# Will this change to a Trainium2 kernel pass its check?

The kernel runs 3 model parts in a row (tinystar, lstm, stablelm) on the 8 cores of one Trainium2 chip. It is written with Tile and Bass and kept as a source tree under src/, which a build step joins into one file. The check builds it, runs it in the instruction-level simulator with the race detector on, and compares the outputs with a reference. The source before the change passes.

## The change

~~~diff
--- a/src/duet.py
+++ b/src/duet.py
@@ -67,16 +67,17 @@
     def pieces(self):
         low, high = (0, 1), (2, 3)
         return (
-            (self.second_drive, self.by_step(2), self.by_step(3), self.own_inputs(0), self.turn(2), self.late(3), self.drive(1, low), self.turn(2)),
-            (self.drive(1, high), self.by_step(4), self.by_step(5), self.own_inputs(1), self.columns, self.late(3), self.drive(2, low),
+            (self.late(3), self.second_drive, self.by_step(2), self.by_step(3), self.own_inputs(0), self.turn(2), self.drive(1, low),
+             self.turn(2)),
+            (self.late(3), self.drive(1, high), self.by_step(4), self.by_step(5), self.own_inputs(1), self.columns, self.drive(2, low),
              self.turn(4)),
-            (self.product(0), self.drive(2, (2,)), self.first_rows, self.by_step(6), self.turn(3), self.late(3), self.drive(2, (3,)),
+            (self.late(3), self.product(0), self.drive(2, (2,)), self.first_rows, self.by_step(6), self.turn(3), self.drive(2, (3,)),
              self.turned_rows(0), self.turn(2), self.warm(4)),
-            (self.statistics, self.turn(1), self.late(3), self.own_inputs(2), self.drive(3, range(4), (0,))),
-            (self.by_step(7), self.turn(2), self.late(3), self.own_inputs(3), self.own_columns, self.qkv(0), self.drive(3, range(4), (1,)),
-             self.turn(2)),
-            (self.turn(4), self.late(4), self.qkv(1), self.turn(1), self.rotate, self.qkv(2), self.turn(1)),
-            (self.product(1), self.queries, self.decode.prepare, self.late(4), self.turn(4), self.scores(0), self.turned_rows(1),
+            (self.late(3), self.statistics, self.turn(1), self.own_inputs(2), self.drive(3, range(4), (0,))),
+            (self.late(3), self.by_step(7), self.turn(2), self.own_inputs(3), self.own_columns, self.qkv(0), self.drive(3, range(4),
+             (1,)), self.turn(2)),
+            (self.late(4), self.turn(4), self.qkv(1), self.turn(1), self.rotate, self.qkv(2), self.turn(1)),
+            (self.late(4), self.product(1), self.queries, self.decode.prepare, self.turn(4), self.scores(0), self.turned_rows(1),
              self.scores(1), self.rows(0)),
             (self.late(4), self.product(2), self.rows(1), self.exp, self.turn(4), self.scores(2), self.weigh(0), self.weigh(1),
              self.turned_rows(2), self.scores(3), self.rows(2, 3), self.spread(0), self.spread(1)),
~~~

## Review

The change moves self.late(3) and self.late(4) to the front of seven rows of pieces in src/duet.py. This look opens the top of that file: what do late, turn and by_step do?

~~~text
$ cat -n src/duet.py | sed -n '1,80p'
1	from src.common import norm
2	from src.common.order import Section
3	from src.common.types import Act
4	from src.common.warm import warm
5	from src.lstm import cell, project, start, steps
6	from src.lstm.config import EARLY
7	from src.stablelm import attend, heads, load, output
8	class Duet:
9	    def __init__(self, lanes, arena, c, ls, sl, keys, stream, exchange, ins, vectors):
10	        self.lanes, self.arena, self.c, self.ls, self.sl, self.stream, self.exchange = lanes, arena, c, ls, sl, stream, exchange
11	        self.keys, self.decode = keys, attend.Decode(lanes.nc, arena, c, sl)
12	        self.own, self.vectors, self.ins = lanes.dma(), vectors, ins
13	    def turn(self, n):
14	        return lambda s: self.keys.turn(s, n)
15	    def pump(self, n):
16	        return lambda s: self.stream.pump(s, n)
17	    def late(self, n):
18	        def piece(s):
19	            s.sp.wait(s.dve, s.dve.n)
20	            self.stream.pump(s, n)
21	        return piece
22	    def drive(self, i, quarters, step=(0, 1)):
23	        return lambda s: cell.drive(s, self.arena, self.c, self.ls, i, quarters, step)
24	    def second_drive(self, s):
25	        s.pe.wait(s.dve, s.dve.n)
26	        self.drive(0, range(4), (1,))(s)
27	    def columns(self, s):
28	        load.columns(s, self.arena, self.c, self.sl, 4)
29	    def warm(self, n):
30	        def piece(s):
31	            warm(s, self.arena, 5, self.c.ident[:], self.ls.w_back[:, 0, :], n)
32	            s.done(s.pe, self.c.ident)
33	        return piece
34	    def by_step(self, n):
35	        return lambda s: s.give(("inputs", n // 2, n % 2), s.dve, cell.by_step(s, s.dve, self.ls, n // 2, n % 2))
36	    def own_inputs(self, i):
37	        def piece(s):
38	            s.sp.wait(s.dve, s.dve.n)
39	            project.own_columns(s, self.c, self.ls, i, self.own)
40	        return piece
41	    def product(self, i):
42	        return lambda s: project.product(s, self.arena, self.c, self.ls, i, 7)
43	    def turned_rows(self, i):
44	        return lambda s: project.turned(s, self.arena, self.c, self.ls, i, 7)
45	    def first_rows(self, s):
46	        project.first_rows(s, self.arena, self.c, self.ls, 6)
47	    def statistics(self, s):
48	        heads.statistics(s, self.sl)
49	    def own_columns(self, s):
50	        load.own_input(s, self.c, self.sl, self.own)
51	    def qkv(self, part):
52	        return lambda s: heads.project(s, self.arena, self.c, self.sl, part)
53	    def rotate(self, s):
54	        heads.rotate(s, self.sl)
55	    def queries(self, s):
56	        heads.spread(s, self.arena, self.c, self.sl, self.decode)
57	    def scores(self, g):
58	        return lambda s: self.decode.scores(s, g)
59	    def rows(self, *groups):
60	        return lambda s: self.decode.rows(s, *groups)
61	    def exp(self, s):
62	        self.c.table(s, Act.Exp)
63	    def weigh(self, g):
64	        return lambda s: self.decode.weigh(s, g)
65	    def spread(self, g):
66	        return lambda s: self.decode.spread(s, g)
67	    def pieces(self):
68	        low, high = (0, 1), (2, 3)
69	        return (
70	            (self.second_drive, self.by_step(2), self.by_step(3), self.own_inputs(0), self.turn(2), self.late(3), self.drive(1, low), self.turn(2)),
71	            (self.drive(1, high), self.by_step(4), self.by_step(5), self.own_inputs(1), self.columns, self.late(3), self.drive(2, low),
72	             self.turn(4)),
73	            (self.product(0), self.drive(2, (2,)), self.first_rows, self.by_step(6), self.turn(3), self.late(3), self.drive(2, (3,)),
74	             self.turned_rows(0), self.turn(2), self.warm(4)),
75	            (self.statistics, self.turn(1), self.late(3), self.own_inputs(2), self.drive(3, range(4), (0,))),
76	            (self.by_step(7), self.turn(2), self.late(3), self.own_inputs(3), self.own_columns, self.qkv(0), self.drive(3, range(4), (1,)),
77	             self.turn(2)),
78	            (self.turn(4), self.late(4), self.qkv(1), self.turn(1), self.rotate, self.qkv(2), self.turn(1)),
79	            (self.product(1), self.queries, self.decode.prepare, self.late(4), self.turn(4), self.scores(0), self.turned_rows(1),
80	             self.scores(1), self.rows(0)),
~~~

The first range showed late as a wait of s.sp on s.dve followed by stream.pump; turn(n) calls keys.turn. In five of the seven rows the change moves the pump ahead of a turn, so the pump may reuse memory that turn has yet to read. This look asks where pump, turn and the classes behind stream and keys are defined and called in src/.

~~~text
$ grep -rnE 'pump|def turn|\.turn\(|Stream|Keys|Duet\(' src
src/duet.py:13:    def turn(self, n):
src/duet.py:14:        return lambda s: self.keys.turn(s, n)
src/duet.py:15:    def pump(self, n):
src/duet.py:16:        return lambda s: self.stream.pump(s, n)
src/duet.py:20:            self.stream.pump(s, n)
src/duet.py:43:    def turned_rows(self, i):
src/duet.py:70:            (self.second_drive, self.by_step(2), self.by_step(3), self.own_inputs(0), self.turn(2), self.late(3), self.drive(1, low), self.turn(2)),
src/duet.py:72:             self.turn(4)),
src/duet.py:73:            (self.product(0), self.drive(2, (2,)), self.first_rows, self.by_step(6), self.turn(3), self.late(3), self.drive(2, (3,)),
src/duet.py:74:             self.turned_rows(0), self.turn(2), self.warm(4)),
src/duet.py:75:            (self.statistics, self.turn(1), self.late(3), self.own_inputs(2), self.drive(3, range(4), (0,))),
src/duet.py:76:            (self.by_step(7), self.turn(2), self.late(3), self.own_inputs(3), self.own_columns, self.qkv(0), self.drive(3, range(4), (1,)),
src/duet.py:77:             self.turn(2)),
src/duet.py:78:            (self.turn(4), self.late(4), self.qkv(1), self.turn(1), self.rotate, self.qkv(2), self.turn(1)),
src/duet.py:79:            (self.product(1), self.queries, self.decode.prepare, self.late(4), self.turn(4), self.scores(0), self.turned_rows(1),
src/duet.py:81:            (self.late(4), self.product(2), self.rows(1), self.exp, self.turn(4), self.scores(2), self.weigh(0), self.weigh(1),
src/duet.py:101:            self.stream.pump(s, 2)
src/duet.py:123:            self.stream.pump(s, len(self.stream.loads) - self.stream.sent)
src/tinystar/start.py:23:    n = moves.turn(s, c, ps, [p.mask[:, j * P:(j + 1) * P] for j in range(2)])
src/tinystar/start.py:34:        stream.pump(s, 2)
src/tinystar/project.py:11:        n = norm.turn(s, c, 6 + h, ps, [p.xn[:, k::KT] for k in range(3 * h, 3 * h + 3)], ready)
src/tinystar/project.py:64:        stream.pump(s, loads)
src/tinystar/ffn.py:55:        stream.pump(s, loads[0])
src/tinystar/ffn.py:67:        stream.pump(s, loads[1])
src/tinystar/ffn.py:77:        stream.pump(s, loads[2])
src/tinystar/attend.py:31:        n = moves.turn(s, self.c, ps, [p.vrow[high, j, :] for j in range(JT)], high)
src/tinystar/attend.py:66:    def turn(self, g, unit):
src/tinystar/attend.py:133:        stream.pump(s, loads)
src/tinystar/attend.py:154:                a.turn(g, unit)
src/schedule.py:5:from src.common.stream import RING, Stream
src/schedule.py:13:from src.stablelm.keys import Keys
src/schedule.py:36:    stream = Stream(lanes)
src/schedule.py:42:    keys, vectors = Keys(sl), lanes.dma()
src/schedule.py:47:        Duet(lanes, arena, c, ls, sl, keys, stream, exchange, ins, vectors).run(outputs)
src/common/norm.py:20:def turn(s, c, bank, ps, tiles, ready):
src/common/norm.py:23:    return moves.turn(s, c, ps, tiles)
src/common/moves.py:2:def turn(s, c, out, tiles, rows=slice(0, P)):
src/common/stream.py:26:class Stream:
src/common/stream.py:33:    def pump(self, s, n=1):
src/lstm/start.py:5:def turned(s, arena, c, p, ready):
(52 lines in all)
~~~

pump and the class Stream are defined in src/common/stream.py, and src/schedule.py builds Stream and Keys. This look asks what pump waits for, which ring it fills and which signals it uses.

~~~text
$ cat -n src/common/stream.py | sed -n '1,80p'
1	RING = 10
2	class Load:
3	    def __init__(self, tensor, *copies, run=None):
4	        self.tensor, self.copies, self.names, self.run = tensor, copies, [tensor.name], run
5	    def over(self, *tensors):
6	        self.names += [t.name for t in tensors]
7	        return self
8	class Slots:
9	    def __init__(self, tensors):
10	        self.tensors, self.put, self.got = tensors, 0, 0
11	    def free(self, s, *tensors):
12	        s.hand(s.pe, *tensors)
13	        for t in tensors:
14	            s.give(t.name, s.pe)
15	    def load(self, view):
16	        self.put += 1
17	        t = self.tensors[(self.put - 1) % len(self.tensors)]
18	        return Load(t, (t[:], view), run=1536)
19	    def halves(self, low, high):
20	        load = self.load(low)
21	        half = load.tensor.shape[0] // 2
22	        return Load(load.tensor, (load.tensor[0:half], low), (load.tensor[half:], high), run=1536)
23	    def take(self):
24	        self.got += 1
25	        return self.tensors[(self.got - 1) % len(self.tensors)]
26	class Stream:
27	    def __init__(self, lanes):
28	        self.lanes = lanes
29	        self.rings = [lanes.dma() for i in range(RING)]
30	        self.loads, self.sent = [], 0
31	    def add(self, loads):
32	        self.loads += loads
33	    def pump(self, s, n=1):
34	        for load in self.loads[self.sent:self.sent + n]:
35	            lane = self.rings[self.sent % RING]
36	            s.sp.wait(lane, lane.n)
37	            s.claim(s.sp, *load.names)
38	            for out, in_ in load.copies:
39	                s.load(lane, out, in_, run=load.run)
40	            s.hand(lane, load.tensor)
41	            s.arrivals.setdefault(load.tensor.name, []).append((lane, lane.n))
42	            self.sent += 1
~~~

Keys is imported in src/schedule.py from src.stablelm.keys. This look asks what turn reads, which tiles it frees and who writes its output.

~~~text
$ cat -n src/stablelm/keys.py | sed -n '1,70p'
1	from src.common.types import F32
2	from src.stablelm.config import CHUNK
3	BLOCK = 4
4	class Keys:
5	    def __init__(self, p):
6	        self.p, self.next = p, 0
7	    def turn(self, s, n):
8	        for q in range(self.next, self.next + n):
9	            i, at = q * BLOCK // CHUNK, q * BLOCK % CHUNK
10	            raw, keys = self.p.raw[i], self.p.keys[i]
11	            s.arrived(s.dve, raw)
12	            s.dve.wait_self()
13	            src = raw[:, at:at + BLOCK, :].rearrange("p b n -> p (b n)").bitcast(F32)
14	            out = keys[:, at:at + BLOCK].rearrange("p b n t -> p (b n t)").bitcast(F32)
15	            s.give(("turned", keys.name), s.dve, s.dve.mark(s.lanes.nc.vector.transpose(out, src)))
16	            s.done(s.dve, raw, keys)
17	        self.next += n
~~~

The grep showed that src/schedule.py builds the stream at line 36 and the keys at line 42. This look asks which loads are queued and in what order.

~~~text
$ cat -n src/schedule.py | sed -n '1,80p'
1	from src.common.arena import Arena
2	from src.common.consts import Consts
3	from src.common.exchange import Exchange
4	from src.common.order import Lanes
5	from src.common.stream import RING, Stream
6	from src.duet import Duet
7	from src.outputs import Outputs
8	from src.lstm import load as lstm_load
9	from src.lstm import start as lstm_start
10	from src.lstm.config import STEPS
11	from src.lstm.plan import Plan as LstmPlan
12	from src.stablelm import load as stablelm_load
13	from src.stablelm.keys import Keys
14	from src.stablelm.plan import Plan as StablelmPlan
15	from src.tinystar import layers as tinystar
16	from src.tinystar import load as tinystar_load
17	from src.tinystar.plan import Plan as TinystarPlan
18	SENDS = 2 + STEPS + STEPS + 1 + 1 + STEPS // 2 + 2 + 2
19	DMAS = RING + 4
20	def all_loads(ins, c, ts, ls, sl):
21	    first, second = tinystar_load.loads(ins, ts, 0), tinystar_load.loads(ins, ts, 1)
22	    keys = stablelm_load.cache(sl.raw, ins["stablelm_k_past"])
23	    values = stablelm_load.cache(sl.values, ins["stablelm_v_past"])
24	    w_q, w_k, w_v, w_o = stablelm_load.weights(ins, sl)
25	    slots = ts.slots.tensors
26	    for i, load in enumerate(values[12:]):
27	        load.over(sl.keys[i])
28	    w_back, w_in, h0a, h0b, c0, *rest = lstm_load.loads(ins, c, ls)
29	    start = [c0.over(slots[6]), h0a.over(slots[0]), h0b.over(slots[1]), *rest]
30	    heads = [*(half.over(slots[0]) for half in w_q), *(half.over(slots[1]) for half in w_k)]
31	    return [*first, *second[:9], w_back, w_in, *second[9:], *keys[:4], *start, *heads, *keys[4:], *w_v, *values, *w_o]
32	def run(tc, ins, outs):
33	    nc = tc.nc
34	    arena, lanes = Arena(nc), Lanes(tc, DMAS)
35	    ts, ls, sl = TinystarPlan(arena), LstmPlan(arena), StablelmPlan(arena)
36	    stream = Stream(lanes)
37	    def first(s, c):
38	        tinystar_load.first(s, ins, c, ts, lanes.dma())
39	    c = Consts(lanes, arena, first)
40	    outputs = Outputs(nc, outs, c.pid)
41	    stream.add(all_loads(ins, c, ts, ls, sl))
42	    keys, vectors = Keys(sl), lanes.dma()
43	    buffers = [*(t[:] for t in (*ts.kvall, *ls.xt, *ls.state, sl.x, *sl.mixall, *sl.y2all)), *outputs.buffers()]
44	    with Exchange(tc, SENDS, buffers) as exchange:
45	        hand_over = lambda s, ready: lstm_start.turned(s, arena, c, ls, ready)
46	        tinystar.run(lanes, arena, c, ts, stream, exchange, ins, vectors, ls.y0, hand_over)
47	        Duet(lanes, arena, c, ls, sl, keys, stream, exchange, ins, vectors).run(outputs)
~~~

pump waits on its ring lane, claims load.names, loads, hands the tensor on and records an arrival; Keys.turn calls arrived and done on DVE, and src/schedule.py line 27 adds the name of a tile of sl.keys to each load of values[12:]. src/schedule.py imports Lanes from src/common/order.py. This look asks how lanes, marks and waits count.

~~~text
$ cat -n src/common/order.py | sed -n '1,80p'
1	class Lane:
2	    def __init__(self, engine, sem):
3	        self.engine, self.sem, self.n, self.seen = engine, sem, 0, {}
4	    def mark(self, inst, by=1):
5	        inst.then_inc(self.sem, by)
6	        self.n += by
7	        return self.n
8	    def wait(self, other, n):
9	        if n > self.seen.get(other, 0):
10	            self.engine.wait_ge(other.sem, n)
11	            self.seen[other] = n
12	    def wait_self(self):
13	        self.wait(self, self.n)
14	class Lanes:
15	    def __init__(self, tc, dmas):
16	        nc = tc.nc
17	        self.tc, self.nc = tc, nc
18	        self.spare = [tc.alloc_semaphore(f"dma{i}") for i in range(dmas)]
19	        self.pe = Lane(nc.tensor, tc.alloc_semaphore("lane_pe"))
20	        self.act = Lane(nc.scalar, tc.alloc_semaphore("lane_act"))
21	        self.dve = Lane(nc.vector, tc.alloc_semaphore("lane_dve"))
22	        self.pool = Lane(nc.gpsimd, tc.alloc_semaphore("lane_pool"))
23	        self.sp = Lane(nc.sync, None)
24	        self.dmas = []
25	    def dma(self):
26	        lane = Lane(None, self.spare.pop(0))
27	        self.dmas.append(lane)
28	        return lane
29	class Section:
30	    def __init__(self, lanes, name):
31	        self.lanes, self.name, self.keys, self.credits, self.arrivals = lanes, name, {}, {}, {}
32	        self.ends, self.hands, self.banks = {}, [], {}
33	        self.pe, self.act, self.dve, self.pool, self.sp = lanes.pe, lanes.act, lanes.dve, lanes.pool, lanes.sp
34	    def _all(self):
35	        return [self.pe, self.act, self.dve, self.pool, self.sp, *self.lanes.dmas]
36	    def __enter__(self):
37	        for lane in self._all():
38	            lane.n, lane.seen = 0, {}
39	        self.guard = self.lanes.tc.tile_critical(name=self.name, done=self.keys)
40	        self.guard.__enter__()
41	        return self
42	    def done(self, lane, *tensors):
43	        self.banks.update({(lane, t.name): (lane.n, t) for t in tensors if t.name.startswith("banks")})
44	        self.ends.setdefault(lane, {}).update((t.name, t) for t in tensors if not t.name.startswith("banks"))
45	    def hand(self, lane, *tensors, skip=0):
46	        self.hands.append((lane, lane.n + skip, tensors))
47	    def early(self, lane, *tensors):
48	        lane.engine.clobber_nop([lane.engine.lower_ap(t[:]) for t in tensors])
49	    def give(self, what, lane, n=None):
50	        self.credits.setdefault(what, []).append((lane, lane.n if n is None else n))
51	    def claim(self, lane, *what):
52	        for one in what:
53	            for other, n in self.credits.pop(one, ()):
54	                lane.wait(other, n)
55	    def arrived(self, lane, tensor):
56	        for dma, n in self.arrivals.get(tensor.name, ()):
57	            lane.wait(dma, n)
58	    def load(self, lane, out, in_, *tensors, engine=None, run=None):
59	        cap = {"max_dma_last_dim": run} if run else {}
60	        n = lane.mark((engine or self.lanes.nc.sync).dma_start(out=out, in_=in_, **cap), 16)
61	        if tensors:
62	            self.done(lane, *tensors)
63	        return n
64	    def __exit__(self, *args):
65	        if args[0] is None:
66	            for (lane, _), (n, bank) in self.banks.items():
67	                self.keys.setdefault((lane.sem, n), []).append(bank[:])
68	            for lane, n, tensors in self.hands:
69	                self.keys.setdefault((lane.sem, min(n, lane.n)), []).extend(t[:] for t in tensors)
70	            for lane in self._all():
71	                if lane.n:
72	                    self.keys.setdefault((lane.sem, lane.n), []).extend(t[:] for t in self.ends.get(lane, {}).values())
73	        return self.guard.__exit__(*args)
~~~

Section.claim makes a lane wait on credits given so far in program order, and claims see only credits of that Section. Hazard one is a pumped load over memory last read by a piece now after late. src/schedule.py builds StablelmPlan from src.stablelm.plan. This look asks how raw, keys, values and the weight tiles are placed and which bytes they share.

~~~text
$ cat -n src/stablelm/plan.py | sed -n '1,80p'
1	from src.common.types import BF16, F32, P
2	from src.stablelm.config import BATCH, CHUNK, GROUPS, HALF, HEADS, KT, OWN, PER, ROT, RUN
3	KB = 1024
4	VALUES = (("ring", 18 * KB), ("ring", 27 * KB), ("ring", 36 * KB), ("ring", 45 * KB), ("raw", 0), ("ring", 0), ("keys", 0), ("keys", 8 * KB))
5	class Plan:
6	    def __init__(self, arena):
7	        const = arena.region("const", skip=14 * KB + 512)
8	        self.rows = const.take("sl_rows", [2 * KT, P], BF16)
9	        self.vec = const.take("sl_vec", [P, 2 * KT], F32)
10	        self.bias = const.take("sl_bias", [1, 3 * OWN], BF16)
11	        self.cs16 = const.take("sl_cs16", [P, 4, ROT], BF16)
12	        self.cs = const.take("sl_cs", [P, 4, ROT], F32)
13	        self.stack = const.take("sl_stack", [P, OWN // HEADS], BF16)
14	        self.place = const.take("sl_place", [P, PER], F32)
15	        self.quarter = const.take("sl_quarter", [P, GROUPS], F32)
16	        self.w = [arena.region("ring", skip=skip * KB).take(f"sl_w{n}", [P, KT, OWN], BF16) for n, skip in (("q", 0), ("k", 9), ("v", 54))]
17	        self.w_o = arena.region("ring", skip=9 * KB).take("sl_w_o", [P, KT, OWN], BF16)
18	        keys = arena.region("keys")
19	        self.keys = [keys.take(f"sl_k{i}", [P, CHUNK, P, 2], BF16) for i in range(BATCH // CHUNK)]
20	        keys = arena.region("keys", skip=P)
21	        self.raw = [keys.take(f"sl_raw{i}", [P, CHUNK, RUN], BF16) for i in range(BATCH // CHUNK)]
22	        places = [(name, skip + at) for name, skip in VALUES for at in (0, 4 * KB)]
23	        self.values = [arena.region(name, skip=skip).take(f"sl_v{i}", [P, CHUNK, RUN], BF16) for i, (name, skip) in enumerate(places)]
24	        early = arena.region("act")
25	        self.x = early.take("sl_x", [P, 8, P], BF16)
26	        self.xown = early.take("sl_xown", [P, OWN], BF16)
27	        self.st = early.take("sl_st", [P, 2, 6], F32)
28	        self.mv = early.take("sl_mv", [P, 2], F32)
29	        self.rstd = early.take("sl_rstd", [P, 1], F32)
30	        self.stat = early.take("sl_stat", [P, 8, GROUPS], F32)
31	        early = arena.region("act", skip=3 * KB)
32	        self.qkv = early.take("sl_qkv", [P, 3 * OWN], F32)
33	        self.rot = early.take("sl_rot", [P, 2, 8 * 2 * ROT], F32)
34	        self.qd = early.take("sl_qd", [P, OWN], BF16)
35	        self.qx = early.take("sl_qx", [P, 2, HEADS, BATCH], BF16)
36	        late = arena.region("act", skip=8 * KB)
37	        self.y2all = [late.take(f"sl_y2all{i}", [P, 8, OWN], BF16) for i in range(2)]
38	        self.xn = arena.region("act", skip=43904).take("sl_xn", [P, HALF], BF16)
39	        dead = arena.region("const", skip=2 * KB)
40	        self.scores = dead.take("sl_scores", [P, GROUPS, P], F32)
41	        self.back = dead.take("sl_back", [P, GROUPS, P], BF16)
42	        self.weights = dead.take("sl_weights", [P, GROUPS, P], BF16)
43	        self.px = [dead.take(f"sl_px{g}", [P, 2, 8, PER], BF16) for g in range(GROUPS)]
44	        self.conv = dead.take("sl_conv", [P, 2, P], F32)
45	        assert dead.at <= arena.region("const", skip=11 * KB).at
46	        self.ht = arena.region("act", skip=26112).take("sl_ht", [P, KT, P], BF16)
47	        late = arena.region("act", skip=16 * KB)
48	        self.m1 = late.take("sl_m1", [P, HEADS, P], BF16)
49	        self.mix32 = late.take("sl_mix32", [P, OWN], F32)
50	        self.mixb = late.take("sl_mixb", [P, OWN], BF16)
51	        self.mixt = [late.take(f"sl_mixt{i}", [P, 2, P // 2], BF16) for i in range(2)]
52	        self.y2 = [late.take(f"sl_y2{i}", [P, OWN], BF16) for i in range(2)]
53	        late = arena.region("act", skip=30 * KB)
54	        self.mixall = [late.take(f"sl_mixall{i}", [P, 8, 2, P // 2], BF16) for i in range(2)]
~~~

src/schedule.py unpacks lstm_load.loads into w_back, w_in, h0a, h0b, c0 and the rest. This look asks how many loads the list holds and what tensors they write.

~~~text
$ cat -n src/lstm/load.py | sed -n '1,60p'
1	import concourse.bass as bass
2	from src.common.stream import Load
3	from src.common.types import P
4	from src.lstm.config import HID
5	def gate_columns(pid, w, src):
6	    view = src.rearrange("(k p) (g c u) -> p g c k u", p=P, g=4, c=8)
7	    return Load(w, *((w[:, :, q * P:(q + 1) * P], view[:, q, bass.ds(pid, 1), :, :].rearrange("p c k u -> p (c k) u")) for q in range(4)))
8	def own(pid, view):
9	    return view[:, bass.ds(pid, 1)]
10	def loads(ins, c, p):
11	    bias = ins["lstm_b_in"].rearrange("(o g c u) -> o g c u", o=1, g=4, c=8)
12	    b_in = Load(p.b_in, *((p.b_in[:, q * P:(q + 1) * P], bias[:, q, bass.ds(c.pid, 1), :].rearrange("o c u -> o (c u)")) for q in range(4)))
13	    c0 = own(c.pid, ins["lstm_c0"].rearrange("b (c u) -> b c u", c=8)).rearrange("b c u -> b (c u)")
14	    b_row = own(c.pid, ins["lstm_b_o"].rearrange("(o c n) -> o c n", o=1, c=8)).rearrange("o c n -> o (c n)")
15	    w_own = own(c.pid, ins["lstm_w_o"].rearrange("(k p) (c u) -> p c k u", p=P, c=8)).rearrange("p c k u -> p (c k) u")
16	    h0 = [Load(t, (t[:], ins["lstm_h0"][:, i * HID // 2:(i + 1) * HID // 2])) for i, t in enumerate(p.h0)]
17	    return [gate_columns(c.pid, p.w_back, ins["lstm_w_back"]), gate_columns(c.pid, p.w_in, ins["lstm_w_in"]), *h0, Load(p.c0, (p.c0[:], c0)),
18	            Load(p.b_row, (p.b_row[:], b_row)), b_in, Load(p.w_own, (p.w_own[:], w_own))]
~~~

Hazard one also needs the load index at which each row of pieces begins, and all_loads begins with first and second[:9] of tinystar. This look asks how many loads tinystar's loads function returns.

~~~text
$ cat -n src/tinystar/load.py | sed -n '1,60p'
1	import concourse.bass as bass
2	from src.common.stream import Load
3	from src.common.types import P, Alu
4	from src.tinystar.config import B_A, B_KV, B_M, B_Q, B_UP, D, E, G_A, G_M, HEADS, KT, SCALE
5	def first(s, ins, c, p, lane):
6	    view = ins["tinystar_x"].rearrange("(i c) d -> i c d", c=8)[:, bass.ds(c.pid, 1), :]
7	    return s.load(lane, p.tokens[:], view.rearrange("i c d -> i (c d)"), p.tokens)
8	def key_value_weights(ins, p, l):
9	    view = lambda name: ins[name][l, :, :].rearrange("(p k) n -> p k n", k=KT)
10	    return Load(p.wkv[l], (p.wkv[l][:, :, 0:E], view("tinystar_w_k")), (p.wkv[l][:, :, E:P], view("tinystar_w_v")))
11	def first_vectors(s, ins, p, l, lane, engine=None):
12	    load = lambda out, in_: s.load(lane, out, in_, engine=engine)
13	    for at, name in ((G_A, "g_a"), (B_A, "b_a")):
14	        load(p.vec16[l][:, at:at + KT], ins["tinystar_" + name][l, :].rearrange("(p k) -> p k", k=KT))
15	    heads = ins["tinystar_b_q"][l, :].rearrange("(h e) -> h e", e=E)
16	    for h, name in enumerate(("b_k", "b_v")):
17	        cols = slice(h * E, (h + 1) * E)
18	        load(p.vrows[l][0:HEADS, cols], heads)
19	        load(p.vrows[l][HEADS:HEADS + 1, cols], ins["tinystar_" + name][l:l + 1, :])
20	    s.done(lane, p.vrows[l], p.vec16[l])
21	def other_vectors(s, ins, p, l, lane):
22	    load = lambda out, in_: s.load(lane, out, in_)
23	    for at, name in ((G_M, "g_m"), (B_M, "b_m")):
24	        load(p.other16[l][:, at - G_M:at - G_M + KT], ins["tinystar_" + name][l, :].rearrange("(p k) -> p k", k=KT))
25	    up = ins["tinystar_b_up"][l, :].rearrange("(b p k) -> p b k", p=P, k=KT)
26	    load(p.other16[l][:, B_UP - G_M:].rearrange("p (b k) -> p b k", k=KT), up)
27	    for h, name in enumerate(("b_o", "b_down")):
28	        load(p.rows[l][0:1, h * D:(h + 1) * D], ins["tinystar_" + name][l:l + 1, :])
29	    s.done(lane, p.rows[l], p.other16[l])
30	def first_columns(s, arena, c, p, l, bank, lane):
31	    nc = s.lanes.nc
32	    n = HEADS + 1
33	    ps = arena.bank16(bank)[:, 0:n]
34	    s.pe.wait(lane, lane.n)
35	    k = s.pe.mark(nc.tensor.transpose(ps, p.vrows[l][:], c.ident[0:n, 0:n]))
36	    s.done(s.pe, p.vrows[l])
37	    s.dve.wait(lane, lane.n)
38	    s.dve.mark(nc.vector.tensor_copy(p.vec[l][:, 0:G_M], p.vec16[l][:]))
39	    s.dve.wait(s.pe, k)
40	    s.dve.mark(nc.vector.tensor_scalar(p.vec[l][:, B_Q:B_KV], ps[:, 0:HEADS], SCALE, None, Alu.mult))
41	    s.dve.mark(nc.vector.tensor_copy(p.vec[l][:, B_KV:B_KV + 1], ps[:, HEADS:n]))
42	    s.done(s.dve, p.vec[l], p.vec16[l])
43	def other_columns(s, p, l):
44	    s.dve.mark(s.lanes.nc.vector.tensor_copy(p.vec[l][:, G_M:B_Q], p.other16[l][:]))
45	    s.done(s.dve, p.vec[l], p.other16[l])
46	def blocks(ins, p, l):
47	    view = lambda name: ins[name][l, :, :].rearrange("(p k) n -> p k n", k=KT)
48	    up = view("tinystar_w_up")
49	    down = ins["tinystar_w_down"][l, :, :].rearrange("(b p k) n -> b p k n", p=P, k=KT)
50	    w_o = ins["tinystar_w_o"][l, :, :].rearrange("(u k e) n -> u e k n", u=2, e=E)
51	    loads = [p.slots.load(view("tinystar_w_q")), p.slots.halves(w_o[0], w_o[1])]
52	    return loads + [p.slots.load(up[:, :, b * D:(b + 1) * D]) for b in range(4)] + [p.slots.load(down[b]) for b in range(4)]
53	def loads(ins, p, l):
54	    return [key_value_weights(ins, p, l), *blocks(ins, p, l)]
~~~

The pumps in project.py, attend.py and ffn.py of tinystar take their counts from arguments called loads; start.py pumps 2. This look asks which numbers reach them, so that the index at the start of Duet.run can be counted.

~~~text
$ grep -rnE 'loads|CHUNK|RUN\b' src
src/duet.py:123:            self.stream.pump(s, len(self.stream.loads) - self.stream.sent)
src/tinystar/project.py:54:def run(lanes, arena, c, p, l, stream, loads):
src/tinystar/project.py:64:        stream.pump(s, loads)
src/tinystar/ffn.py:47:def run(lanes, arena, c, p, l, stream, loads, y=None, tail=None):
src/tinystar/ffn.py:55:        stream.pump(s, loads[0])
src/tinystar/ffn.py:67:        stream.pump(s, loads[1])
src/tinystar/ffn.py:77:        stream.pump(s, loads[2])
src/tinystar/attend.py:128:def run(lanes, arena, c, p, l, stream, loads):
src/tinystar/attend.py:133:        stream.pump(s, loads)
src/tinystar/load.py:51:    loads = [p.slots.load(view("tinystar_w_q")), p.slots.halves(w_o[0], w_o[1])]
src/tinystar/load.py:52:    return loads + [p.slots.load(up[:, :, b * D:(b + 1) * D]) for b in range(4)] + [p.slots.load(down[b]) for b in range(4)]
src/tinystar/load.py:53:def loads(ins, p, l):
src/schedule.py:20:def all_loads(ins, c, ts, ls, sl):
src/schedule.py:21:    first, second = tinystar_load.loads(ins, ts, 0), tinystar_load.loads(ins, ts, 1)
src/schedule.py:28:    w_back, w_in, h0a, h0b, c0, *rest = lstm_load.loads(ins, c, ls)
src/schedule.py:41:    stream.add(all_loads(ins, c, ts, ls, sl))
src/common/stream.py:30:        self.loads, self.sent = [], 0
src/common/stream.py:31:    def add(self, loads):
src/common/stream.py:32:        self.loads += loads
src/common/stream.py:34:        for load in self.loads[self.sent:self.sent + n]:
src/lstm/load.py:10:def loads(ins, c, p):
src/stablelm/config.py:5:RUN = 4 * E
src/stablelm/config.py:7:CHUNK = 8
src/stablelm/config.py:8:PARTS = PER // CHUNK
src/stablelm/plan.py:2:from src.stablelm.config import BATCH, CHUNK, GROUPS, HALF, HEADS, KT, OWN, PER, ROT, RUN
src/stablelm/plan.py:19:        self.keys = [keys.take(f"sl_k{i}", [P, CHUNK, P, 2], BF16) for i in range(BATCH // CHUNK)]
src/stablelm/plan.py:21:        self.raw = [keys.take(f"sl_raw{i}", [P, CHUNK, RUN], BF16) for i in range(BATCH // CHUNK)]
src/stablelm/plan.py:23:        self.values = [arena.region(name, skip=skip).take(f"sl_v{i}", [P, CHUNK, RUN], BF16) for i, (name, skip) in enumerate(places)]
src/stablelm/attend.py:3:from src.stablelm.config import CHUNK, E, HEADS, OWN, PARTS, PER, SCALE
src/stablelm/attend.py:28:            keys = p.keys[b // CHUNK]
src/stablelm/attend.py:30:                last = nc.tensor.matmul(ps[:, :, b % PER], lhsT=keys[:, b % CHUNK, :, t], rhs=p.qx[:, t, :, b], start=b % PER + t == 0,
src/stablelm/attend.py:93:            values, at = p.values[b // CHUNK], b % PER * 8
src/stablelm/attend.py:96:                last = nc.tensor.matmul(ps[:, at:at + 8], lhsT=values[:, b % CHUNK, pair * P:(pair + 1) * P], rhs=p.px[g][:, pair, :, b % PER],
src/stablelm/load.py:4:from src.stablelm.config import CHUNK, E, GROUPS, KT, OWN, PER
src/stablelm/load.py:34:    view = lambda b: src[b:b + CHUNK].rearrange("b h (hi lo) e -> (h hi) b (lo e)", lo=4)
src/stablelm/load.py:35:    return [Load(t, (t[:], view(CHUNK * i)), run=512) for i, t in enumerate(tensors)]
src/stablelm/keys.py:2:from src.stablelm.config import CHUNK
src/stablelm/keys.py:9:            i, at = q * BLOCK // CHUNK, q * BLOCK % CHUNK
~~~

The pieces product and qkv must be known as readers of streamed tiles, and scores as a reader of the keys that turn writes; qkv is heads.project in src/stablelm. This look asks which weights heads.project reads, on which engine, and what it marks as done.

~~~text
$ cat -n src/stablelm/heads.py | sed -n '1,80p'
1	from src.common import moves, norm
2	from src.common.types import P, Alu, Axis
3	from src.stablelm.config import BATCH, E, EPS, GROUPS, HEADS, KT, OWN, PER, ROT
4	def halves(p):
5	    x = p.x[:].rearrange("b r n -> b (r n)")
6	    return [x[:, h * 512:(h + 1) * 512] for h in range(2)]
7	def statistics(s, p):
8	    norm.stats(s, halves(p), p, EPS)
9	    s.hand(s.dve, p.x)
10	def turned(s, arena, c, p):
11	    ready = [norm.centre(s, p.xn[:, h * 512:(h + 1) * 512], x, p) for h, x in enumerate(halves(p))]
12	    s.done(s.dve, p.mv, p.rstd, p.xn, p.x)
13	    for h, lane in enumerate((s.dve, s.act)):
14	        n = norm.turn(s, c, 6 + h, arena.bank16(6 + h), [p.xn[:, k * P:(k + 1) * P] for k in range(4 * h, 4 * h + 4)], ready[h])
15	        lane.wait(s.pe, n)
16	        scaled(s, lane, arena, p, h)
17	    s.done(s.pe, p.xn, c.ident, arena.pairs[3])
18	def scaled(s, lane, arena, p, h):
19	    ps = arena.bank16(6 + h)
20	    for k in (*range(4 * h, 4 * h + 4), *range(8 + 4 * h, 12 + 4 * h)):
21	        i = k % 4
22	        norm.scale(s, lane, p.ht[:, k, :], ps[:, i * P:(i + 1) * P], p.vec[:, k:k + 1], p.vec[:, KT + k:KT + k + 1])
23	    s.give(6 + h, lane)
24	    s.give(("ht", h), lane)
25	    s.done(lane, p.ht, p.vec, arena.pairs[3])
26	def project(s, arena, c, p, n):
27	    nc = s.lanes.nc
28	    bank, cols = 6 + n % 2, slice(n * OWN, (n + 1) * OWN)
29	    s.claim(s.pe, bank)
30	    ps = arena.bank(bank)[:, 0:OWN]
31	    for h in range(2):
32	        s.claim(s.pe, ("ht", h))
33	        for k in (*range(4 * h, 4 * h + 4), *range(8 + 4 * h, 12 + 4 * h)):
34	            nc.tensor.matmul(ps, lhsT=p.ht[:, k, :], rhs=p.w[n][:, k, :], start=k == 0, stop=False)
35	    k = s.pe.mark(nc.tensor.matmul(ps, lhsT=c.ones[:, 0:P], rhs=p.bias[:, cols], start=False, stop=True))
36	    s.give(p.w[n].name, s.pe, k)
37	    lane = s.dve if n % 2 else s.act
38	    s.give(bank, lane, moves.copy_after(s, lane, p.qkv[:, cols], ps, (s.pe, k)))
39	    s.give("qkv", lane)
40	    s.hand(s.pe, p.ht)
41	    s.done(s.pe, p.w[n], p.bias, c.ones, arena.pairs[3])
42	    s.done(lane, p.qkv, arena.pairs[3])
43	def rotate(s, p):
44	    nc = s.lanes.nc
45	    x = p.qkv[:, 0:2 * OWN].rearrange("p (h t r) -> p h t r", h=2 * HEADS, r=ROT)[:, :, 0:2, :]
46	    a, b = (p.rot[:, i, :].rearrange("p (h t r) -> p h t r", t=2, r=ROT) for i in range(2))
47	    s.dve.wait_self()
48	    s.dve.mark(nc.vector.tensor_tensor(a, x, p.cs[:, 0:2, :].unsqueeze(1).to_broadcast([P, 2 * HEADS, 2, ROT]), Alu.mult))
49	    for t in range(2):
50	        one = p.cs[:, 2 + t:3 + t, :].to_broadcast([P, 2 * HEADS, ROT])
51	        s.dve.mark(nc.vector.tensor_tensor(b[:, :, t, :], x[:, :, 1 - t, :], one, Alu.mult))
52	    s.dve.wait_self()
53	    n = s.dve.mark(nc.vector.tensor_tensor(x, a, b, Alu.add))
54	    s.dve.wait_self()
55	    q, k = p.qkv[:, 0:OWN], p.qkv[:, OWN:2 * OWN]
56	    s.dve.mark(nc.vector.tensor_tensor(k, q, k, Alu.mult))
57	    s.dve.wait_self()
58	    s.dve.mark(nc.vector.tensor_reduce(p.stat[:, 7, :], k.rearrange("p (h e) -> p h e", e=E), axis=Axis.X, op=Alu.add))
59	    moves.copy_after(s, s.act, p.qd[:], q, (s.dve, n))
60	    s.done(s.dve, p.qkv, p.rot, p.cs, p.stat)
61	    s.done(s.act, p.qkv, p.qd)
62	def regroup(s, p, ps, values, out, picks, rows=slice(0, P)):
63	    nc, n = s.lanes.nc, rows.stop - rows.start
64	    spread = p.conv[:, picks, 0:n].rearrange("p (c j) -> p c j", j=PER)
65	    cols = n // PER
66	    first = rows.start // PER
67	    wide = values[:, first:first + cols].unsqueeze(2).to_broadcast([P, cols, PER])
68	    k = s.dve.mark(nc.vector.tensor_tensor(spread, wide, p.place[:].unsqueeze(1).to_broadcast([P, cols, PER]), Alu.mult))
69	    s.pe.wait(s.dve, k)
70	    k = s.pe.mark(nc.tensor.matmul(ps[rows, 0:GROUPS], lhsT=p.conv[:, picks, 0:n], rhs=p.quarter[:], start=True, stop=True))
71	    k = moves.copy_after(s, s.dve, out[rows], ps[rows, 0:GROUPS], (s.pe, k))
72	    s.done(s.pe, p.conv, p.quarter)
73	    s.done(s.dve, p.conv, p.place, p.stat)
74	    return k
75	def spread(s, arena, c, p, decode):
76	    cleared = s.dve.mark(s.lanes.nc.vector.memset(p.qx[:], 0.0))
77	    ps = arena.bank16(6)[:, 0:2 * P]
78	    s.claim(s.pe, 6)
79	    n = moves.turn(s, c, ps, [p.qd[:, t::2] for t in range(2)])
80	    for h, lane in enumerate((s.dve, s.act, s.dve, s.act)):
~~~

all_loads gives, in order, 11 first, 9, 2, 2, 4 keys, 6 start, 4 heads, 12 keys, 2 w_v, 16 values and 2 w_o. heads.project has no arrived call for p.w[n]. src/schedule.py calls tinystar.run from layers, and the grep for pump arguments did not show their numbers. This look asks which counts layers passes to project, attend and ffn, so that the index at Duet.run follows.

~~~text
$ cat -n src/tinystar/layers.py | sed -n '1,60p'
1	from src.tinystar import attend, ffn, project, start
2	from src.tinystar.config import E, LAYERS
3	def run(lanes, arena, c, p, stream, exchange, ins, vectors, y, tail):
4	    gap = start.run(lanes, arena, c, p, stream, ins, vectors)
5	    for l in range(LAYERS):
6	        project.run(lanes, arena, c, p, l, stream, (1, 2)[l])
7	        exchange.gather(p.kvall[l][:], p.kv[:])
8	        if l == 0:
9	            start.later(lanes, arena, c, p, ins, gap, vectors)
10	        attend.run(lanes, arena, c, p, l, stream, (6, 5)[l])
11	        if l == 0:
12	            start.second_vectors(lanes, arena, c, p)
13	            lanes.nc.gpsimd.memset(p.qt[E:E + 1, :, :], 0.0)
14	        if l == 0:
15	            ffn.run(lanes, arena, c, p, l, stream, (1, 5, 0))
16	        else:
17	            ffn.run(lanes, arena, c, p, l, stream, (1, 13, 0), y, tail)
~~~

The pump counts are 2, 1, 6, 1, 5, 0, 2, 5, 1, 13, 0, so 36 loads precede Duet and 38 its rows. In the changed rows the loads avoid the section's readers. The order between Sections stays open and is weighed. Will the check pass?

## Verdict

1. The change puts late first in rows 0 to 6. Its sync wait on DVE then does not cover turn, by_step, qkv or scores.
2. Bytes: pumps before the rows give 2+1+6+6+2+5+14+2 = 38 loads. The rows therefore load keys 4-6, 7-9, 10-12 and 13-15, then w_v with value 0, values 1-4 and values 5-8. Turns in rows 0 to 6 touch chunks 0-1, 2-3, 4-6, 6, 7-8, 9-11 and 12-13, so each chunk was sent in an earlier Section. raw[i] and keys[i] lie at 4i KB, raw 128 bytes higher, so these loads and turns are disjoint.
3. Row 4 writes ring 54-62 and 18-22 KB; qkv(0) reads 0-8. Row 5 writes 22-40 KB; qkv(1) and qkv(2) read 9-17 and 54-62. Row 6 writes ring 40-53 KB and raw 0-4; scores(0) reads keys 0-16 KB.
4. Claims: values over keys begin at value 12, in row 7, which is unchanged.
5. own_inputs keeps its own DVE wait, so by_step(7) still precedes its read.
6. Open and heaviest: load 51 shares a ring lane with load 41 (keys 7), formerly turned before late in row 4. Loads 52 and 42 already had this order unguarded inside the Section; Tile likely orders both through done.

Forecast: passes.

## The check

~~~text
tile_stack_tinystar_lstm_stablelm.py: 35 modules, 1620 lines
Relative error of output 0 in the simulator: 4.513e-03
Relative error of output 1 in the simulator: 4.837e-03
Relative error of output 2 in the simulator: 5.944e-03
1 passed
~~~

## What the pass rests on

The check passed. In row 4 the old late stood between by_step(7) and own_inputs(3) and made sync wait for DVE; now the wait inside own_inputs stands alone there. Does the check fail if that wait is taken away?

The wait of sync on DVE inside own_inputs guards the DMA read of xs[3] in row 4. by_step(7) writes xs[3] on DVE in the same Section, and the changed late(3) waits on DVE before by_step(7) is issued, so it no longer covers that write. Without the wait nothing orders the copy on DVE with the DMA of own_columns, and the race detector should likely report a data race on ls_xs3.

~~~diff
--- a/src/duet.py
+++ b/src/duet.py
@@ -35,7 +35,6 @@
         return lambda s: s.give(("inputs", n // 2, n % 2), s.dve, cell.by_step(s, s.dve, self.ls, n // 2, n % 2))
     def own_inputs(self, i):
         def piece(s):
-            s.sp.wait(s.dve, s.dve.n)
             project.own_columns(s, self.c, self.ls, i, self.own)
         return piece
     def product(self, i):
~~~

The build should succeed, and the run should likely stop with a RaceCondition between the DVE copy of by_step(7) into ls_xs3 and the DMA of own_columns that reads ls_xs3 in the Section step4.

~~~text
tile_stack_tinystar_lstm_stablelm.py: 35 modules, 1619 lines
E   concourse.bass_interp.WorkerRaceCondition: Worker process crashed during simulation: 1 (exit code 1), 2 (exit code 1), 3 (exit code 1), 4 (exit code 1), 5 (exit code 1), 6 (exit code 1), 7 (exit code 1), 8 (exit code 1)
E   Worker 1 raised bass_rust.RaceCondition: Single-core race (core 0)
E   READ(timed_kernel/ls_xs3_155) without proper synchronization with prior op WRITE(timed_kernel/ls_xs3_155) which is DVE instruction #197, but this READ is only synchronized with DVE instructions through #196. The current op is SDMA packets on HWDGE queue of SP (qSPDynamicHW) engines 0,1,2,3,4,5,6,7,8,9,10,11,12,13,14,15 (#88 on engine 0).
E   Prior Instruction I-2832 : DVE TensorCopy wait:S[DMAHOSTGEN3_88]>=64 out=[dt.bfloat16@timed_kernel/ls_xs3_155_set+576:[[1152, 128], [1, 576]]] in=[dt.bfloat16@timed_kernel/ls_xt7_146_set:[[576, 128], [1, 72], [72, 8]]]  update:S[lane_dve]++1 layer=timed_kernel
E   Current Instruction I-2837 :  SP DMACopy wait:S[dma13]>=48 out=[dt.bfloat16@timed_kernel/ls_xown_156_set+576:[[768, 128], [96, 2], [1, 96]]] in=[dt.bfloat16@timed_kernel/ls_xs3_155_set:R[SP_tmp_8288][[1152, 128], [576, 2], [1, 96]]] queue=qSPDynamicHW mode=Copy oob_is_err=True cce_op=AluOpType.bypass single_packet=False ant_dge_precooked=False  update:S[dma13]+=16 layer=timed_kernel
E   Prior WRITE AP: PhysicalAccessPattern(ap=[[1152, 128], [1, 576]], offset=576, dtype=dt.bfloat16, dynamic_ap_info=None, memref='timed_kernel/ls_xs3_155', memsetref='timed_kernel/ls_xs3_155_set', shape_register=None, bass_ap=None)
E   Current READ AP: PhysicalAccessPattern(ap=[[1152, 128], [576, 2], [1, 96]], offset=0, dtype=dt.bfloat16, dynamic_ap_info=None, memref='timed_kernel/ls_xs3_155', memsetref='timed_kernel/ls_xs3_155_set', shape_register=None, bass_ap=None)
E   Shadow view of prior WRITE:1462
E   Shadow view of current READ:1482
E   Prior Instruction Traceback:
E     File "test_sim_stack_tinystar_lstm_stablelm.py", line 1161, in test_tile_stack_tinystar_lstm_stablelm
E       _rtest()
E     File "test_sim_stack_tinystar_lstm_stablelm.py", line 867, in test_tile_stack_tinystar_lstm_stablelm
E       _ret = tile_stack_tinystar_lstm_stablelm_kernel(tc, ins, outs)
E     File "src/main.py:9, in tile_stack_tinystar_lstm_stablelm_kernel
E       schedule__run(tc, ins, outs)
E     File "src/schedule.py:47, in schedule__run
E       duet__Duet(lanes, arena, c, ls, sl, keys, stream, exchange, ins, vectors).run(outputs)
E     File "src/duet.py:103, in run
E       lstm_steps__run(lanes, arena, c, ls, n, self.exchange, pieces, sends)
E     File "src/lstm/steps.py:24, in lstm_steps__run
E       piece(s)
E     File "src/duet.py:35, in <lambda>
E       return lambda s: s.give(("inputs", n // 2, n % 2), s.dve, lstm_cell__by_step(s, s.dve, self.ls, n // 2, n % 2))
E     File "src/lstm/cell.py:14, in lstm_cell__by_step
E       n = common_moves__copy(s, lane, p.xs[i][:, t].rearrange("p f (b r) -> p f b r", r=8), view)
E     File "src/common/moves.py:11, in common_moves__copy
E       return lane.mark((nc.scalar.copy if lane is s.act else nc.vector.tensor_copy)(out, in_))
E   Current Instruction Traceback:
E     File "test_sim_stack_tinystar_lstm_stablelm.py", line 1161, in test_tile_stack_tinystar_lstm_stablelm
E       _rtest()
E     File "test_sim_stack_tinystar_lstm_stablelm.py", line 867, in test_tile_stack_tinystar_lstm_stablelm
E       _ret = tile_stack_tinystar_lstm_stablelm_kernel(tc, ins, outs)
E     File "src/main.py:9, in tile_stack_tinystar_lstm_stablelm_kernel
E       schedule__run(tc, ins, outs)
E     File "src/schedule.py:47, in schedule__run
E       duet__Duet(lanes, arena, c, ls, sl, keys, stream, exchange, ins, vectors).run(outputs)
E     File "src/duet.py:103, in run
E       lstm_steps__run(lanes, arena, c, ls, n, self.exchange, pieces, sends)
E     File "src/lstm/steps.py:24, in lstm_steps__run
...
E     File "src/common/order.py:60, in load
E       n = lane.mark((engine or self.lanes.nc.sync).dma_start(out=out, in_=in_, **cap), 16)
E   caused by RuntimeError: in instruction I-2837: OpDebugInfo(OpDebugInfoData { op_name: None, tensorizer_id: None, filename: Some("tile_stack_tinystar_lstm_stablelm.py"), lineno: Some(109), bass_funcname: Some("common_order__Section.load"), kernel_name: Some("test_tile_stack_tinystar_lstm_stablelm:timed_kernel"), 
E   (The other workers' errors are in this exception's `raised`, and on stderr.)
1 failed
~~~

## Why

In row 4 of src/duet.py, by_step(7) writes part of ls_xs3 on DVE, and own_inputs(3) then starts a DMA on the sync queue that reads ls_xs3. Before the change, late(3) stood between them and made sync wait on lane_dve; now late(3) precedes by_step(7), and the wait inside own_inputs(3) alone stands between them. The changed kernel passed. With that wait removed, the run stopped with RaceCondition: the read was synchronized with DVE only through #196, while the write was #197. The runs do not isolate why the loads moved earlier pass, nor the order across Sections of loads sharing a ring lane. In these versions, the read of ls_xs3 in row 4 held where a sync wait on lane_dve stood between by_step(7) and it, and failed where none did.

Read before the verdict: src/duet.py:1-80, src/common/stream.py:1-80, src/stablelm/keys.py:1-70, src/schedule.py:1-80, src/common/order.py:1-80, src/stablelm/plan.py:1-80, src/lstm/load.py:1-60, src/tinystar/load.py:1-60, src/stablelm/heads.py:1-80, src/tinystar/layers.py:1-60.
